# Will this change to a Trainium2 kernel pass its check?

The kernel runs 3 model parts in a row (nemotron, olmoe, olmo) on the 8 cores of one Trainium2 chip. It is written with Tile and Bass and kept as a source tree under src/, which a build step joins into one file. The check builds it, runs it in the instruction-level simulator with the race detector on, and compares the outputs with a reference. The source before the change passes.

## The change

~~~diff
--- a/src/olmo/config.py
+++ b/src/olmo/config.py
@@ -18,6 +18,7 @@
 SCALE = 0.088388348
 NT = 4
 NR = NG // NT
+EARLY = 4
 NEG = -(2.0**100)
 ROW = NL // 2 + 2
 ROWS2 = 64 + B
--- a/src/olmo/loads.py
+++ b/src/olmo/loads.py
@@ -1,23 +1,30 @@
 from src.common.base import KIB
 from src.common.stream import BESIDE, cut, rows_of
-from src.olmo.config import DC, NG, NJ
+from src.olmo.config import DC, EARLY, NG, NJ
+V_AT = 8
 PIECE = {"w_o": 4 * KIB, ("w_up", 1): 4 * KIB, ("w_up", 3): 8 * KIB}
-SHORT_KEYS = 5
-def projection_loads(L):
-    L.w, loads = {}, []
-    for name in ("w_q", "w_k", "w_v"):
+def projection_loads(L, names):
+    loads = []
+    for name in names:
         some, L.w[name] = cut(L.sb.w_qkv, name, rows_of(L.ins[name], DC), [DC], BESIDE)
         loads += some
     return loads
-def cache_loads(L, area, name, short=0):
+def cache_loads(L, area, name, groups, piece=None):
     cache = L.ins[name].rearrange("b h s e -> (b h s e)").rearrange("(g p j e) -> g p j e", g=NG, p=128, j=NJ)
-    piece = lambda g: BESIDE if g < short else None
-    loads, L.w[name] = zip(*(cut(area, f"{name}{g}", cache[g], [NJ], piece(g)) for g in range(NG)))
-    return sum(loads, [])
+    loads = []
+    for g in groups:
+        some, slices = cut(area, f"{name}{g}", cache[g], [NJ], piece)
+        loads += some
+        L.w.setdefault(name, []).append(slices)
+    return loads
 def load_keys(L):
-    L.stream.load("o_keys", projection_loads(L) + cache_loads(L, L.sb.keys, "k_past", SHORT_KEYS))
+    keys = lambda *groups: cache_loads(L, L.sb.keys, "k_past", range(*groups), BESIDE)
+    L.w = {}
+    parts = (keys(0, EARLY), projection_loads(L, ("w_q", "w_k")), keys(EARLY, V_AT), projection_loads(L, ("w_v",)), keys(V_AT, NG))
+    L.kt = [load.tile for k in (0, 2, 4) for load in parts[k]]
+    L.stream.load("o_keys", sum(parts, []))
 def load_values(L):
-    L.stream.load("o_values", cache_loads(L, L.sb.values, "v_past"))
+    L.stream.load("o_values", cache_loads(L, L.sb.values, "v_past", range(NG)))
 def load_out_gate_up(L):
     loads, L.w["w_o"] = cut(L.sb.w_o, "w_o", rows_of(L.ins["w_o"], DC), [DC], PIECE["w_o"])
     L.w |= {"w_gate": [], "w_up": []}
--- a/src/olmo/plan.py
+++ b/src/olmo/plan.py
@@ -12,7 +12,6 @@
     "x_halves": Span(SIDE + 22 * KIB, 8 * KIB, "e.gather", "o.start"),
     "x": Span(R2 + 6176, 4096, "o.start", "o.mlp"),
     "work": Span(R5, 5632, "o.start", "o.values"),
-    "kt": Span(SIDE + 8 * KIB, 24 * KIB, "o.attend", "o.attend"),
     "weights": Span(LOW + 48 * KIB, 16 * KIB, "o.values", "o.values"),
     "mlp": Span(SIDE + 8 * KIB, 24 * KIB, "o.project", "o.finish"),
     "rows": Span(LOW + 32 * KIB, 10 * KIB, "o.mlp", "o.finish"),
--- a/src/olmo/scores.py
+++ b/src/olmo/scores.py
@@ -1,25 +1,24 @@
 from src.common.base import BF16
 from src.common.pe import in_banks, transposed
-from src.olmo.config import NG, NJ, NR, NT
+from src.olmo.config import EARLY, NG, NR, NT
 from src.olmo.qkv import finish_qk, project_v
-KT_SLOTS = 6
+Q_READY = 9
 def all_scores(L):
-    L.kt_slots = L.sb.kt.slots(KT_SLOTS, [128, NJ, 128], BF16, "kt")
-    kt = {}
-    for g in range(NG):
-        kt[g] = keys_transpose(L, g)
-        if g == 2:
+    for g in range(EARLY, NG):
+        keys_transpose(L, g)
+        if g == Q_READY - 1:
+            finish_qk(L)
             open_scores(L)
-        if g == NT - 1:
-            finish_qk(L)
+            for rnd in range(Q_READY // NT):
+                scores(L, rnd)
             project_v(L)
-        if g % NT == 0 and g:
-            scores(L, g // NT - 1, kt)
-    scores(L, NR - 1, kt)
+    scores(L, NR - 1)
+def early_keys(L):
+    for g in range(EARLY):
+        keys_transpose(L, g)
 def keys_transpose(L, g):
-    kt = next(L.kt_slots)
-    in_banks(L, "kt", kt[:], 4 if g == NG - 1 else 8, transposed(L, L.w["k_past"][g]), BF16)
-    return kt
+    size = 4 if g == NG - 1 else 8
+    in_banks(L, "kt", L.kt[g][:], size, transposed(L, L.w["k_past"][g]), BF16)
 def open_scores(L):
     L.ps_s = [L.ps("s", [128, 512 if k < 4 else 128]) for k in range(5)]
     a = L.mask_a[:].rearrange("p s i -> p (s i)")
@@ -27,11 +26,11 @@
         b = L.mask_b[:, :4] if k < 4 else L.mask_b[:, 4:]
         for t in range(NT):
             L.nc.tensor.matmul(ps[32 * t : 32 * t + 32, :], a, b, start=True, stop=False)
-def scores(L, rnd, kt):
+def scores(L, rnd):
     last = rnd == NR - 1
     for k, ps in enumerate(L.ps_s):
         for t in range(NT):
             g = NT * rnd + t
-            cols = kt[g][:, 4 * k : 4 * k + 4, :] if k < 4 else L.kt_new[:, g]
+            cols = L.kt[g][:, 4 * k : 4 * k + 4, :] if k < 4 else L.kt_new[:, g]
             L.nc.tensor.matmul(ps[32 * t : 32 * t + 32, :], L.qm[:, rnd, t, :], cols, start=False, stop=last)
 
--- a/src/schedule.py
+++ b/src/schedule.py
@@ -18,7 +18,7 @@
 from src.olmo.mlp import mlp
 from src.olmo.plan import BANKS as O_BANKS
 from src.olmo.project import project as o_project
-from src.olmo.scores import all_scores
+from src.olmo.scores import all_scores, early_keys
 from src.olmo.values import mix
 from src.olmoe import attend as e_attend
 from src.olmoe import finish as e_finish
@@ -86,6 +86,7 @@
         enter("e.finish")
         o_loads.load_values(o)
         e_finish.finish(e, o.x_halves)
+        early_keys(o)
 def olmo(enter, e, o, p):
     enter("o.start")
     with o.xchg.block("olmo", o_qkv.make_room(o), o_finish.TRANSFERS, own_sends=True):
~~~

## Review

The diff drops the "kt" span from src/olmo/plan.py, stores transposed keys in L.kt = load.tile, and starts transposes after e_finish.finish. This read of src/olmo/plan.py, named by the diff, asks where keys, w_qkv, values and the PSUM banks lie and over which phases they live.

~~~text
$ cat -n src/olmo/plan.py | sed -n '1,60p'
1	from src.common.arena import LOW, MID, R2, R3, R4, R5, R6, SIDE, Span
2	from src.common.base import KIB
3	AREAS = {
4	    "w_qkv": Span(MID, 24 * KIB, "e.down", "o.attend"),
5	    "keys": Span(MID + 24 * KIB, 48 * KIB, "e.down", "o.attend"),
6	    "values": Span(LOW, 48 * KIB, "e.finish", "o.values"),
7	    "w_o": Span(MID, 8 * KIB, "o.values", "o.project"),
8	    "gate_up": Span(MID + 8 * KIB, 64 * KIB, "o.values", "o.mlp"),
9	    "w_down": Span(LOW, 32 * KIB, "o.project", "o.mlp"),
10	    "shared": Span(R3, 9216, "o.start", "o.finish"),
11	    "shared_late": Span(R2, 6176, "o.start", "o.finish"),
12	    "x_halves": Span(SIDE + 22 * KIB, 8 * KIB, "e.gather", "o.start"),
13	    "x": Span(R2 + 6176, 4096, "o.start", "o.mlp"),
14	    "work": Span(R5, 5632, "o.start", "o.values"),
15	    "kt": Span(SIDE + 8 * KIB, 24 * KIB, "o.attend", "o.attend"),
16	    "weights": Span(LOW + 48 * KIB, 16 * KIB, "o.values", "o.values"),
17	    "mlp": Span(SIDE + 8 * KIB, 24 * KIB, "o.project", "o.finish"),
18	    "rows": Span(LOW + 32 * KIB, 10 * KIB, "o.mlp", "o.finish"),
19	    "const": Span(R4, 9216, "e.expand", "o.finish"),
20	    "small": Span(R6, 5984, "e.expand", "o.finish"),
21	}
22	SHORT = ("xt", "v", "t", "kt", "et", "mixt", "mt", "hidt", "warm")
23	LONG = ("qk", "ss", "col", "rot", "s", "mix", "den", "gain", "y", "x1", "gu", "z", "sum")
24	BANKS = {
25	    "short": (0, 1, 2), **dict.fromkeys(SHORT, "short"),
26	    "long": (3, 4, 5, 6, 7), **dict.fromkeys(LONG, "long"),
27	}
~~~

src/olmo/plan.py lines 4-5 place w_qkv and keys from e.down to o.attend, and lines 24-25 put "kt" on banks 0 to 2. src/olmo/loads.py imports cut and BESIDE from src/common/stream.py: what is load.tile, how large is a BESIDE piece, and what orders loads against their readers?

~~~text
$ cat -n src/common/stream.py | sed -n '1,75p'
1	from typing import Any, NamedTuple
2	from src.common.base import BF16, KIB
3	from src.common.order import hold, let_go
4	BESIDE = 2 * KIB
5	class Load(NamedTuple):
6	    tile: Any
7	    source: Any
8	    part: Any = None
9	    piece: int | None = None
10	    def start(self, queue):
11	        kw = {} if self.piece is None else {"max_dma_last_dim": self.piece}
12	        return queue.dma_start(out=self.tile[:] if self.part is None else self.part, in_=self.source, **kw)
13	def cut(area, name, source, sizes, piece=None):
14	    loads, slices, at = [], [], 0
15	    for n in sizes:
16	        tile = area.tile([source.shape[0], n, *source.shape[2:]], BF16, f"{name}_{at}")
17	        loads.append(Load(tile, source[:, at : at + n], piece=piece))
18	        slices += [tile[:, i] for i in range(n)]
19	        at += n
20	    return loads, slices
21	def rows_of(weight, k):
22	    return weight.rearrange("(p k) n -> p k n", k=k)
23	class Stream:
24	    LANES = 8
25	    def __init__(self, tc):
26	        self.tc, self.nc = tc, tc.nc
27	        self.lanes = [tc.alloc_semaphore(f"lane{k}") for k in range(self.LANES)]
28	        self.loads, self.last = 0, {}
29	    def load(self, name, loads, after=()):
30	        done, count = {}, {}
31	        with self.tc.tile_critical(name=f"load_{name}", done=done) as section:
32	            for load in loads:
33	                lane = self.lanes[self.loads % self.LANES]
34	                self.loads += 1
35	                if before := count.get(lane, 0):
36	                    self.nc.sync.wait_ge(lane, before)
37	                count[lane] = before + 16
38	                load.start(self.nc.sync).then_inc(lane, 16)
39	                done[lane, count[lane]] = [load.tile]
40	                self.last[lane] = load.tile
41	        for one in after:
42	            hold(self.tc, section, one, "DMA engines reserved for an exchange")
43	    def single(self, load, beside):
44	        inst = load.start(self.nc.sync)
45	        for one in beside:
46	            let_go(self.tc, inst, one, "they write other partitions")
47	    def small(self, name, loads):
48	        sem = self.tc.alloc_semaphore(f"small_{name}")
49	        tiles = list({id(load.tile): load.tile for load in loads}.values())
50	        with self.tc.tile_critical(name=f"small_{name}", done={(sem, 16 * len(loads)): tiles}):
51	            for load in loads:
52	                load.start(self.nc.scalar).then_inc(sem, 16)
53	    def landed(self):
54	        return list(self.last.values())
~~~

In src/common/stream.py load.tile is the tile cut from the area (lines 16-17), BESIDE is 2 KiB (line 4), and lines 31-40 hand each lane count to its tile. The diff writes L.kt[g] through in_banks and transposed: where are they and early_keys' neighbours?

~~~text
$ grep -rnE 'def (in_banks|transposed|ps|slots|open_scores|finish_qk|project_v|enter|hold|let_go|start)\b|\bkt\b|qk_done|landed|load_keys|load_values|all_scores|\.kt_new' src
src/nemotron/start.py:9:def start(L):
src/nemotron/qkv.py:15:def project_v(L, lo, hi, part="all"):
src/schedule.py:21:from src.olmo.scores import all_scores
src/schedule.py:84:        o_loads.load_keys(o)
src/schedule.py:87:        o_loads.load_values(o)
src/schedule.py:99:        all_scores(o)
src/common/layer.py:16:        landed = [*self.stream.landed(), *self.xchg.landed, *read]
src/common/layer.py:17:        sp.keepalive_nop([sp.lower_ap(t[:]) for t in landed])
src/common/arena.py:40:    def slots(self, n, shape, dtype, name):
src/common/arena.py:68:    def enter(self, stage):
src/common/stream.py:10:    def start(self, queue):
src/common/stream.py:53:    def landed(self):
src/common/order.py:3:def hold(tc, inst, one, reason):
src/common/order.py:6:def let_go(tc, inst, one, reason):
src/common/exchange.py:15:        self.landed = []
src/common/exchange.py:22:            self.slots, self.landed = list(self.cc.sems), list(outs)
src/common/pe.py:19:def in_banks(L, name, out, size, fill, dtype=F32, move=None):
src/common/pe.py:32:def transposed(L, blocks, ident=None):
src/olmo/plan.py:15:    "kt": Span(SIDE + 8 * KIB, 24 * KIB, "o.attend", "o.attend"),
src/olmo/plan.py:22:SHORT = ("xt", "v", "t", "kt", "et", "mixt", "mt", "hidt", "warm")
src/olmo/scores.py:6:def all_scores(L):
src/olmo/scores.py:7:    L.kt_slots = L.sb.kt.slots(KT_SLOTS, [128, NJ, 128], BF16, "kt")
src/olmo/scores.py:8:    kt = {}
src/olmo/scores.py:10:        kt[g] = keys_transpose(L, g)
src/olmo/scores.py:17:            scores(L, g // NT - 1, kt)
src/olmo/scores.py:18:    scores(L, NR - 1, kt)
src/olmo/scores.py:20:    kt = next(L.kt_slots)
src/olmo/scores.py:21:    in_banks(L, "kt", kt[:], 4 if g == NG - 1 else 8, transposed(L, L.w["k_past"][g]), BF16)
src/olmo/scores.py:22:    return kt
src/olmo/scores.py:23:def open_scores(L):
src/olmo/scores.py:30:def scores(L, rnd, kt):
src/olmo/scores.py:35:            cols = kt[g][:, 4 * k : 4 * k + 4, :] if k < 4 else L.kt_new[:, g]
src/olmo/prepare.py:23:    L.kt_new = tile([128, NG, GP, SG], BF16, "kt_new")
src/olmo/prepare.py:26:    clear(nc, L.kt_new, L.qm, L.v_new)
src/olmo/loads.py:17:def load_keys(L):
src/olmo/loads.py:19:def load_values(L):
src/olmo/qkv.py:45:def project_v(L):
src/olmo/qkv.py:54:def finish_qk(L):
src/olmo/qkv.py:67:    new = L.kt_new[:].rearrange("p g i s -> p (g i) s")[:, :, 0].rearrange("p (b h) -> p b h", h=HL)
~~~

The grep put in_banks at src/common/pe.py:19 and transposed at line 32, and all_scores at src/schedule.py:99; field use was shown only in part. The in-place transpose depends on in_banks: which bank does each batch take, which engine moves it back, and does one batch write blocks that a later batch still reads?

~~~text
$ cat -n src/common/pe.py | sed -n '1,60p'
1	from src.common.base import ACT, ALU, F32, bcast_mid
2	def accumulate(nc, out, pairs, start=True, stop=True, each=None, **how):
3	    pairs = list(pairs)
4	    for i, (lhsT, rhs) in enumerate(pairs):
5	        last = nc.tensor.matmul(
6	            out, lhsT=lhsT, rhs=rhs, start=start and i == 0, stop=stop and i == len(pairs) - 1, **how
7	        )
8	        if each:
9	            each(last)
10	    return last
11	def side_by_side(nc, out, width, pairs, start=True, stop=True):
12	    for i, (lhsT, rhs) in enumerate(pairs):
13	        nc.tensor.matmul(
14	            out[:, i * width : (i + 1) * width], lhsT=lhsT, rhs=rhs, start=start and i == 0, stop=stop,
15	            skip_group_check=True,
16	        )
17	def copy_by(nc, k):
18	    return nc.scalar.copy if k % 2 else nc.vector.tensor_copy
19	def in_banks(L, name, out, size, fill, dtype=F32, move=None):
20	    n = out.shape[1]
21	    for k, at in enumerate(range(0, n, size)):
22	        part = out[:, at : min(at + size, n)]
23	        ps = L.ps(name, list(part.shape), dtype)
24	        for i in range(part.shape[1]):
25	            fill(ps[:, i], at + i)
26	        if move:
27	            last = move(k, part, ps[:])
28	        else:
29	            last = copy_by(L.nc, k)(out=part, in_=ps[:])
30	        first = last if at == 0 else first
31	    return first
32	def transposed(L, blocks, ident=None):
33	    ident = L.c.ident[:] if ident is None else ident
34	    return lambda ps, i: L.nc.tensor.transpose(ps, blocks[i], ident)
35	def move_scaled(nc, k, out, ps, gain):
36	    if k % 2 == 0:
37	        return nc.vector.tensor_tensor(out=out, in0=ps, in1=bcast_mid(gain, out.shape[2]), op=ALU.mult)
38	    for j in range(out.shape[1]):
39	        last = nc.scalar.activation(out=out[:, j], in_=ps[:, j], func=ACT.Copy, scale=gain[:, j : j + 1])
40	    return last
41	def times_gain(L, gain, size):
42	    return lambda k, out, ps: move_scaled(L.nc, 0, out, ps, gain[:, size * k : size * (k + 1)])
43	def by_dve(L):
44	    return lambda _, out, ps: L.nc.vector.tensor_copy(out, ps)
45	def row_to_all(nc, ps, row, ones):
46	    nc.tensor.matmul(ps, lhsT=ones, rhs=row, start=True, stop=True)
47	def spread_rows(nc, ps, rows, spread):
48	    accumulate(nc, ps, ((spread[:, j], rows[:, j]) for j in range(8)))
49	def keep_warm(L, n, bank="warm", behind=None, each=lambda inst: inst):
50	    if not n:
51	        return
52	    nc, zeros, cols = L.nc, L.c.zeros, L.warm_cols
53	    ps = L.ps(bank)
54	    if behind is not None:
55	        k = behind.shape[0]
56	        each(nc.tensor.matmul(ps[:, :8], lhsT=zeros[:k, :128], rhs=behind, start=True, stop=True))
57	    for _ in range(n):
58	        nc.tensor.matmul(ps[:, 0:cols], lhsT=zeros[:, 0:128], rhs=zeros[:, 0:cols], start=True, stop=True)
~~~

The earlier grep put load_keys at src/schedule.py:84, load_values at 87 and all_scores at 99; the diff puts one early_keys call between the last two. This read asks which stage holds at each of those lines, and what PE work or exchange stands before early_keys and before all_scores.

~~~text
$ cat -n src/schedule.py | sed -n '40,119p'
40	    olmoe(p.arena.enter, n, e, o)
41	    olmo(p.arena.enter, e, o, p)
42	def nemotron(enter, n, e):
43	    enter("n.start")
44	    n_start(n)
45	    enter("n.attend")
46	    n_attend(n)
47	    enter("n.project")
48	    sent = n_project(n)
49	    enter("n.up")
50	    n_loads.load_third(n, [sent])
51	    n.c.fill_rest()
52	    e_prepare.load_small_inputs(e)
53	    e_prepare.make_constants(e)
54	    n_expand(n)
55	    enter("n.down")
56	    e_loads.load_ahead(e)
57	    e_prepare.finish_constants(e)
58	    e.x = e.sb.x.tile([NEXT_T, NEXT_D], BF16, "e_x")
59	    with n.xchg.block("sum", (*n_down.make_room(n), e.x), n_down.TRANSFERS + n_finish.TRANSFERS):
60	        n_down.contract(n)
61	        enter("n.finish")
62	        n_finish.finish(n, e.x, lambda: e_prepare.spread_input_gain(e))
63	def olmoe(enter, n, e, o):
64	    enter("e.attend")
65	    with e.xchg.block("rows", e_attend.make_room(e), e_attend.TRANSFERS, own_sends=True):
66	        e_attend.attend(e)
67	        n_finish.store(n, e.x)
68	        enter("e.rows")
69	        rows(e)
70	        enter("e.share")
71	        share(e)
72	    enter("e.overflow")
73	    overflow(e)
74	    keep_warm(e, WARM_X2)
75	    enter("e.gather")
76	    o.x_halves = o.sb.x_halves.tile([B, 2 * D], BF16, "x_halves")
77	    with e.xchg.block("hidden", (*e_finish.make_room(e), o.x_halves), e_finish.TRANSFERS):
78	        e_gather(e)
79	        enter("e.expand")
80	        e_expand(e)
81	        o_prepare.load_small_inputs(o)
82	        o_prepare.make_constants(o)
83	        enter("e.down")
84	        o_loads.load_keys(o)
85	        e_down(e)
86	        enter("e.finish")
87	        o_loads.load_values(o)
88	        e_finish.finish(e, o.x_halves)
89	def olmo(enter, e, o, p):
90	    enter("o.start")
91	    with o.xchg.block("olmo", o_qkv.make_room(o), o_finish.TRANSFERS, own_sends=True):
92	        o_qkv.take_x(o)
93	        o_qkv.project_qk(o)
94	        o_prepare.build_rotation(o)
95	        o_qkv.rotate_qk(o)
96	        e_finish.store(e)
97	        keep_warm(o, WARM_K)
98	        enter("o.attend")
99	        all_scores(o)
100	        enter("o.values")
101	        o_loads.load_out_gate_up(o)
102	        mix(o)
103	        enter("o.project")
104	        o_project(o)
105	        enter("o.mlp")
106	        mlp(o)
107	        enter("o.finish")
108	        o_finish.finish(o)
109	        p.settle(read=(o.row_b,), written=(o.ss_mine, o.a_mine, o.b_mine, o.z_mine, o.d_mine, o.v_new))
~~~

src/common/pe.py lines 21-29 give each batch its own output blocks, filled by PE and copied by vector for even k, scalar for odd k; in src/schedule.py the diff puts early_keys behind line 88, after finish in stage e.finish and before the olmo exchange of line 91. The diff moves finish_qk ahead of open_scores: which banks and tiles do finish_qk and project_v take?

~~~text
$ cat -n src/olmo/qkv.py | sed -n '1,80p'
1	from src.common.base import ACT, ALU, BF16, F32, N_CORES
2	from src.common.constants import clear
3	from src.common.norms import inverse_sqrt, share_sums, totals_along
4	from src.common.pe import accumulate, in_banks
5	from src.olmo.config import B, D, DC, GP, HD, HL, NG, NL, NR, NT, ROW, ROWS2, SG
6	def make_room(L):
7	    tile, late = L.sb.shared.tile, L.sb.shared_late.tile
8	    L.ss_all = tile([N_CORES, 2 * B], F32, "ss_all")
9	    L.a_all = tile([B, N_CORES, NL], BF16, "a_all")
10	    L.b_all = tile([B, N_CORES, ROW], F32, "b_all")
11	    L.z_all = late([B, N_CORES, NL], BF16, "z_all")
12	    L.d_all = late([ROWS2, 4, ROW], F32, "d_all")
13	    clear(L.nc, L.d_all)
14	    L.v_dram = L.nc.dram_tensor("v_new_rows", [B, NL], BF16)
15	    return L.ss_all, L.a_all, L.b_all, L.z_all, L.d_all
16	def take_x(L):
17	    nc, x = L.nc, L.x_halves
18	    L.xt = L.sb.work.tile([128, DC, B], BF16, "xt")
19	    def both_halves(ps, c):
20	        pairs = ((x[:, D * t + c : D * (t + 1) : DC], L.c.ident[:B, :B]) for t in range(2))
21	        accumulate(nc, ps, pairs, each=L.xchg.reader(x))
22	    in_banks(L, "xt", L.xt[:], DC // 2, both_halves)
23	    L.xn = L.sb.x.tile([B, D], BF16, "xn")
24	    L.xchg.received(nc.vector.tensor_tensor(L.xn[:], x[:, 0:D], x[:, D : 2 * D], ALU.add), x)
25	def project_qk(L):
26	    nc, work = L.nc, L.sb.work.tile
27	    L.ps_qk = L.ps("qk", [128, 2 * HL, B])
28	    for t, name in enumerate(("w_q", "w_k")):
29	        for h in range(HL):
30	            pairs = ((w[:, h * HD : (h + 1) * HD], L.xt[:, c, :]) for c, w in enumerate(L.w[name]))
31	            accumulate(nc, L.ps_qk[:, HL * t + h, :], pairs)
32	    sq = work([128, 2 * HL, B], BF16, "sq")
33	    nc.scalar.activation(sq[:], L.ps_qk[:], ACT.Square)
34	    ps_ss = L.ps("ss", [1, 2, B])
35	    accumulate(nc, ps_ss[:], ((L.c.ones[:, 0:1], sq[:, h :: HL, :]) for h in range(HL)))
36	    L.ss_mine = share_sums(L, L.ss_all, ps_ss[:].rearrange("o t b -> o (t b)"), L.sb.work, nc.vector.tensor_copy)
37	def rotate_qk(L):
38	    nc, work = L.nc, L.sb.work.tile
39	    qkg = work([128, 2 * HL, B], F32, "qkg")
40	    nc.vector.tensor_tensor(qkg[:], L.ps_qk[:], L.gqk.unsqueeze(2).to_broadcast([128, 2 * HL, B]), ALU.mult)
41	    ps = L.ps("rot", [128, 2 * HL, B])
42	    nc.tensor.matmul(ps[:], L.rot[:], qkg[:], start=True, stop=True)
43	    L.qk_rot = work([128, 2 * HL, B], F32, "qk_rot")
44	    nc.scalar.copy(L.qk_rot[:], ps[:])
45	def project_v(L):
46	    nc = L.nc
47	    ps_v = L.ps("v", [B, NL])
48	    accumulate(nc, ps_v[:], ((L.xt[:, c, :], w) for c, w in enumerate(L.w["w_v"])))
49	    vn = L.sb.work.tile([B, NL], BF16, "vn")
50	    nc.scalar.copy(vn[:], ps_v[:])
51	    nc.gpsimd.dma_start(out=L.v_dram[:, :], in_=vn[:])
52	    src = L.v_dram.rearrange("b n -> (b n)").rearrange("(g i e) -> i g e", g=NG, i=GP)
53	    nc.gpsimd.dma_start(out=L.v_new[0:128:SG, :, :], in_=src)
54	def finish_qk(L):
55	    nc, work = L.nc, L.sb.work.tile
56	    ps_t = L.ps("t", [128, 2, B])
57	    totals_along(L, ps_t[:].rearrange("p t b -> p (t b)"), L.ss_all, slice(0, 2 * B))
58	    r = work([128, 2, B], F32, "r_qk")
59	    inverse_sqrt(nc, r[:], ps_t[:], L.eps, 1.0 / D)
60	    factor = lambda t: r[:, t, :].unsqueeze(2).to_broadcast([128, B, HL])
61	    heads = lambda t: L.qk_rot[:, HL * t : HL * (t + 1), :].rearrange("p h b -> p b h")
62	    qt = work([128, B, HL], BF16, "qt")
63	    nc.vector.tensor_tensor(qt[:], heads(0), factor(0), ALU.mult)
64	    q = qt[:].rearrange("p b h -> p (b h)").rearrange("p (s t i) -> p s t i", s=NR, t=NT)
65	    for s in range(NR):
66	        nc.vector.tensor_copy(L.qm[:, s, :, GP * s : GP * (s + 1)], q[:, s])
67	    new = L.kt_new[:].rearrange("p g i s -> p (g i) s")[:, :, 0].rearrange("p (b h) -> p b h", h=HL)
68	    nc.vector.tensor_tensor(new, heads(1), factor(1), ALU.mult)
~~~

The grep put slots at src/common/arena.py:40 and enter at line 68. Stage e.finish now runs o's transposes on bank "kt", so this read asks how areas and PSUM banks are opened and freed per stage, and whether two layers sharing a bank are ordered.

~~~text
$ cat -n src/common/arena.py | sed -n '1,80p'
1	from collections import Counter
2	from contextlib import contextmanager
3	from itertools import combinations
4	from types import SimpleNamespace
5	from typing import NamedTuple
6	from src.common.base import BF16, F32, KIB, bytes_of
7	from src.common.stages import STAGES
8	SBUF_BYTES = 212832
9	BANK_BYTES = 2 * KIB
10	LOW = 0
11	MID = 64 * KIB
12	SIDE = 128 * KIB
13	R0 = 160 * KIB
14	R1 = R0 + 2560
15	R2 = R1 + 4096
16	R3 = R2 + 12288
17	R4 = R3 + 9216
18	R5 = R4 + 9216
19	R6 = R5 + 5632
20	class Span(NamedTuple):
21	    at: int
22	    size: int
23	    first: str
24	    last: str
25	    def holds(self, stage):
26	        return STAGES.index(self.first) <= STAGES.index(stage) <= STAGES.index(self.last)
27	    def meets(self, other):
28	        bytes_meet = self.at < other.at + other.size and other.at < self.at + self.size
29	        return bytes_meet and (self.holds(other.first) or other.holds(self.first))
30	class Area:
31	    def __init__(self, arena, name, span):
32	        self.arena, self.name, self.span, self.next = arena, name, span, 0
33	    def tile(self, shape, dtype, name, at=None):
34	        start = self.next if at is None else at
35	        end = start + bytes_of(shape, dtype)
36	        self.next = max(self.next, end)
37	        assert end <= self.span.size, f"{self.name}: {name} ends {end - self.span.size} bytes too late"
38	        assert self.span.holds(self.arena.now), f"{self.name} is not there in {self.arena.now}"
39	        return self.arena.sbuf.tile(shape, dtype, name=name, offset=self.span.at + start)
40	    def slots(self, n, shape, dtype, name):
41	        for turn in range(1 << 30):
42	            yield self.tile(shape, dtype, name, at=turn % n * bytes_of(shape, dtype))
43	class Banks:
44	    def __init__(self, arena, plan):
45	        self.arena, self.plan, self.turns = arena, plan, Counter()
46	        for name in plan:
47	            assert isinstance(plan[name], int) or self._ring(name), f"{name} has no banks"
48	    def _ring(self, name):
49	        while isinstance(self.plan[name], str):
50	            name = self.plan[name]
51	        return name
52	    def __call__(self, name, shape=None, dtype=F32):
53	        ring = self._ring(name)
54	        bank = self.plan[ring]
55	        if not isinstance(bank, int):
56	            bank = bank[self.turns[ring] % len(bank)]
57	            self.turns[ring] += 1
58	        shape = shape or [128, BANK_BYTES // (2 if dtype == BF16 else 4)]
59	        return self.arena.psum.tile(shape, dtype, name=f"ps_{name}", offset=BANK_BYTES * bank)
60	class Arena:
61	    def __init__(self, sbuf, psum, plans):
62	        self.sbuf, self.psum, self.plans, self.now = sbuf, psum, plans, STAGES[0]
63	        spans = {f"{layer}.{name}": span for layer, plan in plans.items() for name, span in plan.items()}
64	        for name, span in spans.items():
65	            assert span.at % 32 == 0 and span.at + span.size <= SBUF_BYTES, f"{name} is outside SBUF"
66	        for (a, one), (b, other) in combinations(spans.items(), 2):
67	            assert not one.meets(other), f"{a} and {b} share bytes in one stage"
68	    def enter(self, stage):
69	        assert STAGES.index(stage) >= STAGES.index(self.now), f"{stage} comes before {self.now}"
70	        self.now = stage
71	    def areas(self, layer):
72	        return SimpleNamespace(**{k: Area(self, f"{layer}.{k}", span) for k, span in self.plans[layer].items()})
73	@contextmanager
74	def open_arena(tc, plans):
75	    with tc.tile_pool(name="sbuf", bufs=1) as sbuf, tc.psum_pool(name="psum", bufs=1) as psum:
76	        yield Arena(sbuf, psum, plans)
~~~

Hazards: o's "kt" banks 0-2 against e's PSUM banks live in e.finish, lane counts after load_values, engine order inside the hidden exchange, and in-place key writes. src/common/arena.py lines 52-59 take a fixed bank, or the next bank of a ring by turn. This grep of src/olmoe asks which of its tiles use which banks and when.

~~~text
$ grep -rnE 'L\.ps\(|in_banks\(|BANKS|\"(short|long)\"|: \(?[0-7](, [0-7])*\)?,|keep_warm\(|dict.fromkeys|ps_[a-z]+ =|Span\(' src/olmoe
src/olmoe/down.py:7:    ps_y = [L.ps("y", [T, HALF]) for _ in range(2)]
src/olmoe/down.py:14:        ps = L.ps("dn", [128, DT])
src/olmoe/down.py:24:    ps = L.ps("dn", [128, DT])
src/olmoe/down.py:39:    ps = L.ps("last_rows", [128, 4, 128], BF16)
src/olmoe/down.py:46:    ps = L.ps("by_token", [128, 4, T])
src/olmoe/experts.py:13:    L.ps_g, L.ps_u = (L.ps(name, [128, F]) for name in ("gate", "up"))
src/olmoe/experts.py:14:    L.ps_last = [L.ps("last", [128, F // 2]) for _ in range(2)]
src/olmoe/experts.py:22:    keep_warm(L, 46)
src/olmoe/experts.py:29:    banks, move = [L.ps("gather", [128, 4, 128]) for _ in range(4)], times_gain(L, L.gm, 4)
src/olmoe/experts.py:49:            keep_warm(L, wait)
src/olmoe/experts.py:75:    in_banks(L, "hidT", L.hidT[:], 2, transposed(L, [hid[:, k::4] for k in range(4)]), BF16)
src/olmoe/routing.py:7:    ps = L.ps("gates", [T, X])
src/olmoe/routing.py:18:    ps = L.ps("slot", [T, n])
src/olmoe/routing.py:35:    in_banks(L, "put", L.put[:], TEAM, transposed(L, blocks), BF16, by_dve(L))
src/olmoe/routing.py:40:    ps = L.ps("count", [1, 8 * X])
src/olmoe/routing.py:53:    ps = L.ps("scales", [128, XC + 1])
src/olmoe/overflow.py:20:    in_banks(L, "over", hT[:], 4, columns, F32, times_gain(L, L.gm, 4))
src/olmoe/overflow.py:33:    ps_o = L.ps("over_out", [T, DT])
src/olmoe/overflow.py:37:            ps = L.ps("over", [T, F])
src/olmoe/overflow.py:45:        in_banks(L, "over", hidT[:], 4, transposed(L, [hid[:, i::4] for i in range(4)]), BF16, by_dve(L))
src/olmoe/rows.py:20:    keep_warm(L, 16)
src/olmoe/rows.py:27:    in_banks(L, "part", by_columns(part), 1, columns)
src/olmoe/rows.py:35:    in_banks(L, "x2", by_columns(rows), 1, lambda ps, n: accumulate(L.nc, ps, pairs(n), each=each))
src/olmoe/plan.py:4:    "w_qkv": Span(SIDE, 24 * KIB, "n.down", "e.attend"),
src/olmoe/plan.py:5:    "w_o": Span(SIDE + 24 * KIB, 8 * KIB, "e.attend", "e.rows"),
src/olmoe/plan.py:6:    "half_0": Span(LOW, 64 * KIB, "n.down", "e.gather"),
src/olmoe/plan.py:7:    "gate_1": Span(MID, 32 * KIB, "e.rows", "e.expand"),
src/olmoe/plan.py:8:    "up_1": Span(MID + 32 * KIB, 32 * KIB, "e.share", "e.expand"),
src/olmoe/plan.py:9:    "w_down": Span(LOW, 64 * KIB, "e.expand", "e.down"),
src/olmoe/plan.py:10:    "x": Span(R4, 4096, "n.down", "e.share"),
src/olmoe/plan.py:11:    "x_work": Span(MID, 8 * KIB, "e.attend", "e.attend"),
src/olmoe/plan.py:12:    "work": Span(MID + 32 * KIB, 32 * KIB, "e.attend", "e.rows"),
src/olmoe/plan.py:13:    "part": Span(R2 + 8 * KIB, 4096, "e.rows", "e.rows"),
src/olmoe/plan.py:14:    "x2_rows": Span(R1, 4096, "e.share", "e.share"),
src/olmoe/plan.py:15:    "shared": Span(R3, 9216, "e.attend", "e.gather"),
src/olmoe/plan.py:16:    "hid_all": Span(SIDE + 8 * KIB, 4 * KIB, "e.gather", "e.down"),
src/olmoe/plan.py:17:    "full": Span(SIDE + 12 * KIB, 8 * KIB, "e.gather", "o.start"),
src/olmoe/plan.py:18:    "junk": Span(R4, 4096, "e.gather", "e.gather"),
src/olmoe/plan.py:19:    "late": Span(R2, 11 * KIB, "e.gather", "e.finish"),
src/olmoe/plan.py:20:    "y": Span(R2 + 11 * KIB, 1024, "e.down", "o.start"),
(68 lines in all)
~~~

src/schedule.py line 88 runs e_finish.finish just before early_keys, in the hidden exchange of line 77, and line 96 runs e_finish.store afterwards. This read of src/olmoe/finish.py asks which PE, vector and scalar work stands ahead of the transposes and which PSUM tiles are still read later.

~~~text
$ cat -n src/olmoe/finish.py | sed -n '1,75p'
1	from src.common.base import ALU, BF16
2	from src.common.routes import store_on_rank0
3	from src.olmoe.config import DT, F, NEXT_T, T, TEAM
4	TRANSFERS = 2 + TEAM
5	def make_room(L):
6	    L.hid_all = L.sb.hid_all.tile([128, TEAM, F], BF16, "hid_all")
7	    L.full = [[L.sb.full.tile([T, DT], BF16, f"full{t}{m}") for m in range(TEAM)] for t in range(2)]
8	    halves = [t for team in L.full for t in team]
9	    for t in halves:
10	        L.nc.gpsimd.memset(t[:], 0.0)
11	    return L.hid_all, *halves
12	def finish(L, x_next):
13	    L.xchg.hand_on(x_next, slice(0, NEXT_T), L.y[0:NEXT_T, :].unsqueeze(1))
14	    groups = [(m, m + TEAM) if m else (TEAM,) for m in range(TEAM)]
15	    L.xchg.collect_by_ports(lambda r: L.full[r // TEAM][r % TEAM], L.y, groups)
16	def store(L):
17	    moves = []
18	    for m in range(TEAM):
19	        mine = L.full[0][m] if m else L.y
20	        res = L.sb.out.tile([T, DT], BF16, f"res{m}")
21	        L.nc.vector.tensor_tensor(out=res[:], in0=mine[:], in1=L.full[1][m][:], op=ALU.add)
22	        moves.append((L.out[:, DT * m : DT * (m + 1)], res[:]))
23	    store_on_rank0(L.tc, moves)
~~~

The early grep showed src/common/exchange.py lines 15 and 22 setting slots and landed. early_keys is inside the hidden block opened at src/schedule.py line 77, so this read asks what the block's sends, receipts and exit wait for.

~~~text
$ cat -n src/common/exchange.py | sed -n '1,80p'
1	from contextlib import contextmanager
2	from src.common.base import GROUPS, N_CORES
3	from src.common.collect import PointToPoint
4	from src.common.order import let_go
5	SLOTS = "R p f -> S p R f"
6	STACK = "R a f -> S (R a) f"
7	SLICES = "R p S f -> S p R f"
8	COLUMNS = "R p (S f) -> S p R f"
9	TOKEN_ROWS = "R (S a) f -> S (R a) f"
10	class Exchange(PointToPoint):
11	    def __init__(self, tc):
12	        self.tc, self.nc = tc, tc.nc
13	        self.cc, self.slots = None, []
14	        self.sends = {}
15	        self.landed = []
16	        self.own, self.sources = None, []
17	    @contextmanager
18	    def block(self, name, outs, transfers, own_sends=False):
19	        with self.tc.collective(
20	            replica_groups=GROUPS, sems=transfers + own_sends, shared_outs=[t[:] for t in outs], stream=name
21	        ) as self.cc:
22	            self.slots, self.landed = list(self.cc.sems), list(outs)
23	            self.own, self.sources = self.slots.pop() if own_sends else None, []
24	            yield self
25	            if own_sends:
26	                total = len(self.sources) * self.nc.gpsimd.remote_dma_broadcast_local_sem_inc
27	                self.cc.wait_inc(self.own, total, acquire_for_writing=self.sources, block_collective=True)
28	        assert not self.slots, f"{name}: {len(self.slots)} semaphores too many"
29	        self.cc = None
30	    def slot(self):
31	        return self.slots.pop(0)
32	    def _broadcast(self, dst, src, **pattern):
33	        sem = self.slot()
34	        inc = self.cc.remote_dma_broadcast_einops(
35	            dst, src, remote_sem=sem, **pattern, **({"local_sem": self.own} if self.own else {})
36	        )
37	        self.sources.append(src)
38	        self.sends.setdefault(dst.tensor.name, []).append(self.cc.last_trigger)
39	        return self.cc.wait_inc(sem, inc, acquire=[dst])
40	    def gather(self, dst, src, pattern=SLOTS):
41	        return self._broadcast(dst, src, repeat=pattern)
42	    def scatter(self, dst, src, pattern=SLICES):
43	        return self._broadcast(dst, src, rearrange=pattern)
44	    def hand_on(self, x, rows, src):
45	        columns = x[rows].rearrange("t (g r f) -> t g r f", g=src.shape[1], r=N_CORES)
46	        return self.gather(columns, src, "R p g f -> S p g R f")
47	    def received(self, inst, tile):
48	        for send in self.sent(tile):
49	            let_go(self.tc, inst, send, "the receive semaphore covers the send to oneself")
50	        return inst
51	    def reader(self, tile):
52	        return lambda inst: self.received(inst, tile)
53	    def sent(self, tile):
54	        return self.sends[tile[:].tensor.name]
~~~

The last grep was cut at 40 of 68 lines, so e's banks stay open; finish.py lines 12-15 take no PSUM tile, and exchange.py lines 18-29 show no wait at exit except with own_sends. Following "y" and "dn" of src/olmoe/down.py: which banks hold them, and does every read come inside down?

~~~text
$ grep -rnE 'ps_y|L\.y\b|\"dn\"|\*\*dict|^BANKS|^    \"[a-z0-9_]+\": *(\(|[0-9]|\"|\*)|^(SHORT|LONG|[A-Z_]+) = \(|by_token|last_rows' src/olmoe
src/olmoe/down.py:7:    ps_y = [L.ps("y", [T, HALF]) for _ in range(2)]
src/olmoe/down.py:8:    add_to(L, ps_y, L.half_ident[:], L.x2_cols, start=True)
src/olmoe/down.py:9:    add_to(L, ps_y, L.c.ident[:], L.over)
src/olmoe/down.py:11:    steps = last_expert_by_token(L)
src/olmoe/down.py:14:        ps = L.ps("dn", [128, DT])
src/olmoe/down.py:19:            by_token = next(steps)
src/olmoe/down.py:22:            add_to(L, ps_y, L.put[:, r - 1], dns[(r - 1) % 2])
src/olmoe/down.py:24:    ps = L.ps("dn", [128, DT])
src/olmoe/down.py:28:    add_to(L, ps_y, L.put[:, r - 1], dns[(r - 1) % 2])
src/olmoe/down.py:32:        add_to(L, ps_y, by_token[:, i], L.w["w_down"][XT - 1][i])
src/olmoe/down.py:33:    add_to(L, ps_y, L.put[rows, r], dn[rows], stop=True)
src/olmoe/down.py:34:    L.y = L.sb.y.tile([T, DT], BF16, "y")
src/olmoe/down.py:36:        copy_by(nc, n)(out=L.y[:, HALF * n : HALF * (n + 1)], in_=ps_y[n][:])
src/olmoe/down.py:37:def last_expert_by_token(L):
src/olmoe/down.py:39:    ps = L.ps("last_rows", [128, 4, 128], BF16)
src/olmoe/down.py:43:    rows = tile([128, 4, 128], BF16, "last_rows")
src/olmoe/down.py:46:    ps = L.ps("by_token", [128, 4, T])
src/olmoe/down.py:49:    out = tile([128, 4, T], BF16, "last_by_token")
src/olmoe/down.py:58:def add_to(L, ps_y, lhsT, rhs, start=False, stop=False):
src/olmoe/down.py:60:        accumulate(L.nc, ps_y[n][:], [(lhsT, rhs[:, HALF * n : HALF * (n + 1)])], start=start, stop=stop)
src/olmoe/plan.py:29:ATTENTION = ("ga", "xT", "g", "r", "st", "qkT", "s", "rn", "pT", "m")
src/olmoe/plan.py:30:ROWS = ("part", "gates", "gm", "slot", "put", "count", "x2")
src/olmoe/plan.py:31:EXPERTS = ("scales", "hidT", "last_rows", "by_token", "dn")
src/olmoe/plan.py:32:BANKS = {
src/olmoe/plan.py:33:    "warm": 7,
src/olmoe/plan.py:34:    "qk": 5, "v": 6, "turns": (0, 1, 2, 3, 4), **dict.fromkeys(ATTENTION + ROWS, "turns"),
src/olmoe/plan.py:35:    "over": (0, 1, 2, 3, 4), "over_out": 5,
src/olmoe/plan.py:36:    "gather": (1, 2, 3, 4), "gate": 0, "up": 5, "last": (6, 1),
src/olmoe/plan.py:37:    "tail": (2, 3, 4, 0, 1), **dict.fromkeys(EXPERTS, "tail"), "y": (5, 6),
src/olmoe/finish.py:13:    L.xchg.hand_on(x_next, slice(0, NEXT_T), L.y[0:NEXT_T, :].unsqueeze(1))
src/olmoe/finish.py:15:    L.xchg.collect_by_ports(lambda r: L.full[r // TEAM][r % TEAM], L.y, groups)
src/olmoe/finish.py:19:        mine = L.full[0][m] if m else L.y
~~~

src/common/stream.py line 31 opens tile_critical with done counts that start from zero in each load, and lanes are shared by o_keys and o_values. Does the library show, at tile_critical and at its done argument, how a lane is reset while readers of earlier loads may still be waiting?

~~~text
$ grep -rnE 'def tile_critical|\bdone\b.*(sem|critical|count|tile)|(critical|sem).*\bdone\b|sem_clear.*critical|critical.*clear' lib/concourse
(library or docs, not printed)
~~~

The lane-reset question stays open: the grep pointed to tile_critical at lib/concourse/tile_rust.pyi line 849, whose text was not read. The bank question is answered by src/olmoe/plan.py lines 31-37 and down.py lines 34-36: "y" uses 5 and 6, and ps_y is copied out inside down. Does the changed kernel pass the check?

## Verdict

1. The change drops the kt slots, transposes each key group into its own load tile, runs four groups in e.finish, reorders loads and puts finish_qk before open_scores.
2. In-place writes: pe.py lines 21-29 fill a PSUM part from blocks at..at+size, then copy it to those same blocks. The copy needs that PSUM result; a later batch reads other blocks. Closed within a group.
3. Memory: olmo/plan.py line 5 holds keys through o.attend, which contains scores; arena.py lines 66-67 reject spans that share bytes in one stage. Removing the span frees its bytes and ends the reuse of its six slots.
4. Banks: "kt" takes 0, 1, 2. In e.finish, finish.py lines 12-15 open no PSUM tile. "dn" and its kin use 0-4, "y" 5 and 6; ps_y is copied out at down.py lines 35-36. Reuse is ordered likely by Tile's tracking, which was not read.
5. finish_qk takes "t", a short bank, and needs ss_all (qkv.py line 57) as well as qk_rot, so moving it before the five "s" banks blocks nothing visible; qm and kt_new precede scores.
6. Lanes: stream.py lines 33-39 keep a count per lane. load_values precedes the key readers before and after the change, yet the reset inside tile_critical was not read, so this stays open.
7. Engine order: early transposes wait for key loads queued ahead of the values; exchange.py lines 18-29 add no exit wait for "hidden". The heaviest risk is step 6; it likely holds.

Forecast: passes.

## The check

~~~text
tile_stack_nemotron_olmoe_olmo_b.py: 49 modules, 2597 lines
Relative error of output 0 in the simulator: 6.282e-03
Relative error of output 1 in the simulator: 7.243e-03
Relative error of output 2 in the simulator: 8.839e-03
1 passed
~~~

## What the pass rests on

The check printed 1 passed for the changed kernel. src/common/stream.py lines 35-36 make sync wait for a lane's earlier load before the next one of the same section, on which early readers of keys rest. Following that wait_ge: what does the library call a SemaphoreRace?

~~~text
$ grep -rnE 'SemaphoreRace|semaphore race|Semaphore race' lib/concourse
(library or docs, not printed)
~~~

The earlier grep pointed to tile_critical at lib/concourse/tile_rust.pyi line 849, left unread, so the lane-reset question stayed open. This read asks what the done argument demands of the counts and how a lane used by a second section is counted.

~~~text
$ cat -n lib/concourse/tile_rust.pyi | sed -n '845,920p'
(library or docs, not printed)
~~~

line 42 of the stub race_detector.pyi makes SemaphoreRace a kind of RaceCondition and gives no rule, and tile_rust.pyi lines 849-855 show just the signature, so lane reset stays open. Do the docs state the rule for done counts and for DMA increments that share a semaphore?

~~~text
$ grep -rnE 'done=|[Ss]emaphore ?[Rr]ace|same semaphore|one semaphore|then_inc\(.*16' docs
(library or docs, not printed)
~~~

docs/trainium-docs/programming-models/02-tile.md line 147 closes the lane-reset question: done values count from a section's entry and sections may share a semaphore; 05-dma-engines.md line 152 says that, with two DMAs in flight on one semaphore, a wait for the count of one can pass before that one has fully landed. Does the Tile page, around lines 135 to 165, say what removing the lane wait violates?

~~~text
$ cat -n docs/trainium-docs/programming-models/02-tile.md | sed -n '116,170p'
(library or docs, not printed)
~~~

The Tile page, lines 157 and 169, answers that with done= Tile's count of each listed semaphore runs on from section to section within one context, and that ordering a body's instructions among themselves is left to the kernel. That closes lane reset, and the wait in stream.py lines 35-36 supplies such an order. What does the check report when only o_keys loses that wait?

In src/common/stream.py lines 35-36 the sync engine waits for a lane's earlier load before the next load of the same section on that lane starts. Readers of early key groups wait for a lane value of 16 above the section's base, while later loads of o_keys reuse the lane. Without the wait two loads on one lane can be in flight, and the value of 16 can be met by a mixture of their increments, so the early transposes no longer know that their keys have landed. The race detector should then report a SemaphoreRace.

~~~diff
--- a/src/common/stream.py
+++ b/src/common/stream.py
@@ -32,7 +32,7 @@
             for load in loads:
                 lane = self.lanes[self.loads % self.LANES]
                 self.loads += 1
-                if before := count.get(lane, 0):
+                if (before := count.get(lane, 0)) and name != "o_keys":
                     self.nc.sync.wait_ge(lane, before)
                 count[lane] = before + 16
                 load.start(self.nc.sync).then_inc(lane, 16)
~~~

The build likely succeeds, and the simulator's race detector likely stops the run with SemaphoreRace on a lane semaphore, raised for a wait for the first load of a reused lane in o_keys.

~~~text
tile_stack_nemotron_olmoe_olmo_b.py: 49 modules, 2597 lines
E   concourse.bass_interp.WorkerRaceCondition: Worker process crashed during simulation: 1 (exit code 1), 2 (exit code 1), 4 (exit code 1), 5 (exit code 1), 6 (exit code 1), 7 (exit code 1), 8 (exit code 1)
E   Worker 1 raised bass_rust.SemaphoreRace: PE (I-8576) waits for semaphore $103 lane2 >= 160, which can be met by SP (I-4518) (incremented it to 160) and also by SP (I-4518) (incremented it to 160), SP (I-4526) (incremented it to 176), SP (I-4672) (incremented it to 192): on hardware the wait may pass after either.
E   (The other workers' errors are in this exception's `raised`, and on stderr.)
1 failed
~~~

## Why

In src/common/stream.py, lines 30-39, within one load call sync waits for a lane's earlier load before starting the next on that lane, and each lane count is listed with its own tile. With this wait the changed kernel passed. With the wait taken from o_keys alone it failed: the detector reported a SemaphoreRace, since the wait of PE I-8576 for lane2 >= 160 could be met by SP I-4518 and also by I-4518, I-4526 and I-4672 together. The message does not say whether I-8576 is an early transpose. The wait was there before the change, and the runs do not isolate the in-place copies, the banks of "kt" or the move of finish_qk. In these runs the kernel passed where sync waited for a lane's earlier o_keys load before the next, and failed where that wait was gone.

Read before the verdict: src/olmo/plan.py:1-60, src/common/stream.py:1-75, src/common/pe.py:1-60, src/schedule.py:40-119, src/olmo/qkv.py:1-80, src/common/arena.py:1-80, src/olmoe/finish.py:1-75, src/common/exchange.py:1-80.
